# Will this change to a Trainium2 kernel pass its check?

The kernel runs 3 model parts in a row (gemma, jetmoe, whisper) on the 8 cores of one Trainium2 chip. It is written with Tile and Bass and kept as a source tree under src/, which a build step joins into one file. The check builds it, runs it in the instruction-level simulator with the race detector on, and compares the outputs with a reference. The source before the change passes.

## The change

~~~diff
--- a/src/common/exchange.py
+++ b/src/common/exchange.py
@@ -81,7 +81,7 @@
         self._sent()
         self.unread.append((lane, EVERY_PAIR, [src for _, src in every]))
         return Arrival(self, slot, EVERY_PAIR, [dst for dst, _ in every])
-    def root(self, place, src, landing, tracked=False, settle=False):
+    def root(self, place, src, landing, tracked=False):
         slot, lane, topology = self.arrivals.pop(0), None if tracked else self._lane(), self.net.topology
         self.unread_by_root += [] if tracked else [(lane, src)]
         for arm, rank in topology.arms(POOL):
@@ -93,9 +93,13 @@
             self.cc.remote_dma(
                 place(rank), src, remote_sem=slot, pid=root.pnc, routing_id=root.rid, dma_engine_mask=mask, **how
             )
-            for sent_on, source in self.unread_by_root if settle else ():
-                self.cc.wait_inc(sent_on, mask.bit_count(), acquire_for_writing=[source])
         self._sent()
+    def settle_root(self):
+        for arm, rank in self.net.topology.arms(POOL):
+            if rank:
+                count = self.net.topology.engines(arm, 0).bit_count()
+                for sent_on, source in self.unread_by_root:
+                    self.cc.wait_inc(sent_on, count, acquire_for_writing=[source])
     def _settle_oldest(self):
         lane, count, sources = self.unread.pop(0)
         self.cc.wait_inc(lane, count, acquire_for_writing=sources, block_collective=True)
--- a/src/common/plan.py
+++ b/src/common/plan.py
@@ -115,14 +115,14 @@
         "shared_rows": (6, 7),
         "gathered": (1, 2, 3, 4, 5, 7),
         "cut": ({"vector": 0, "scalar": 1}, {"vector": 2, "scalar": 3}, {"vector": 4}, {"scalar": 5}),
-        "turned": ((6, 7), (6, 7), (6, 7), (6, 7)),
-        "sums": ({"vector": 0, "scalar": 1}, {"vector": 2, "scalar": 3}, {"vector": 2}, {"scalar": 3}),
+        "turned": ((6, 7), (6, 7), (4, 5), (4, 5)),
+        "sums": ({"vector": 0, "scalar": 1}, {"vector": 2, "scalar": 3}, {"vector": 1}, {"scalar": 1}),
     },
     "whisper": {
-        "ln_rows": 5,
-        "b_qkv": 4,
-        "hT": (7, 5),
-        "x_own": 4,
+        "ln_rows": 3,
+        "b_qkv": 0,
+        "hT": (0, 2),
+        "x_own": 7,
         "qk": 6,
         "v": 7,
         "qkT": 5,
@@ -132,6 +132,8 @@
         "self_mix": 5,
         "memT": (0, 1),
         "kv": (2, 3, 4),
+        "memT_first": (0, 2),
+        "kv_first": (3, 4),
         "kv_last": (6, 7),
         "columns": (5, 6),
         "gram": 7,
--- a/src/jetmoe/combine.py
+++ b/src/jetmoe/combine.py
@@ -62,7 +62,7 @@
             return near[ts(rank % 2, OWN), rank // 2, :]
         return far[0][ts(rank - IN_SBUF[i], OWN), :]
     landing = [near[:], *(rows[:, :] for rows in far)]
-    k.ex.root(place, near[0:OWN, 0, :], landing, settle=i == len(BATCHES) - 1)
+    k.ex.root(place, near[0:OWN, 0, :], landing)
 def store(k, i):
     cols, n = batch_columns(i), IN_SBUF[i] * QOWN
     out = k.out[:, cols].rearrange("(b q) f -> b q f", b=TB)
--- a/src/jetmoe/down.py
+++ b/src/jetmoe/down.py
@@ -38,6 +38,11 @@
             mm = down_matmul(k, piece[:, ts(a * cols + c, P)], fb, blk)
             sems = [ends[blk]] if fb == NF - 1 and blk in ends else []
             p.signal(mm, *(sems + [p.freed] * ((a, c) == order[-1])))
+def windows(k, g, at, n):
+    if g < LAST:
+        return k.yw[:, at : at + n]
+    at -= k.yw.shape[1]
+    return k.yw_late[:, at : at + n]
 def cut_windows(k, p, g, name):
     if name not in CUT_BANKS[g]:
         return
@@ -47,13 +52,15 @@
     sums = SUMS.of_bank(k.bank[b], n)
     for c in range(N_CORES):
         src = sums[:, :, bass.ds(k.start_of[c], WIN)].rearrange("p a (u r) -> p a u r", u=2)
-        dst = k.yw[:, at : at + n, :, c, :]
+        dst = windows(k, g, at, n)[:, :, :, c, :]
         last = nc.vector.tensor_copy(dst, src) if name == "vector" else nc.scalar.copy(dst, src)
     last.then_inc(p.cut[g], 1)
 def turn_windows(k, p, g):
     nc, ident = k.nc, k.const.ident
     first, n = GROUPS[g]
-    nc.tensor.wait_ge(p.cut[g], len(CUT_BANKS[g]))
+    for other in range(N_GROUPS):
+        if other == g or other >= LAST and g >= LAST:
+            nc.tensor.wait_ge(p.cut[other], len(CUT_BANKS[other]))
     if g == 0:
         nc.tensor.wait_ge(p.sent, TB)
     elif TURN_BANKS[g] == TURN_BANKS[g - 1]:
@@ -61,7 +68,8 @@
     for u, b in enumerate(TURN_BANKS[g]):
         tb = k.bank[b][:].bitcast(BF16)
         for a in range(n):
-            mm = nc.tensor.transpose(tb[:, ts(a, P)], k.yw[:, first + a, u].rearrange("p s r -> p (s r)"), ident[:])
+            rows = windows(k, g, first + a, 1)[:, 0, u].rearrange("p s r -> p (s r)")
+            mm = nc.tensor.transpose(tb[:, ts(a, P)], rows, ident[:])
             p.signal(mm, *[p.turned[g]] * (a == n - 1))
 def copy_rows(k, p, g, name):
     u, width = ("vector", "scalar").index(name), GROUPS[g][1] * P
@@ -96,21 +104,21 @@
                 cut_windows(k, p, g, name)
                 copy_rows(k, p, g, name)
         k.nc.gpsimd.wait_ge(p.freed, SEND_BEHIND)
+def rest_section(k, p):
+    done = {(p.full[3], 1): [k.hid, k.bank[4], k.bank[5], *piece_slots(k, FIRST, len(DOWN))]}
+    with critical(k, "rest", done):
+        down_pieces(k, p, range(FIRST, len(DOWN)))
+def last_cuts_section(k, p):
+    with critical(k, "last_cuts", {(p.cut[2], 1): [k.bank[4], k.hT], (p.cut[3], 1): [k.bank[5], k.hT]}):
+        for name in ("vector", "scalar"):
+            for g in (2, 3):
+                cut_windows(k, p, g, name)
 def last_rows_section(k, p):
-    b = k.bank
-    done = {
-        (p.rows[3], 2): [k.y_send[LAST], k.yw, k.const.ident, b[6], b[7]],
-        (p.full[3], 1): [k.hid, *piece_slots(k, FIRST, len(DOWN))],
-        (p.cut[2], 1): [b[4]],
-        (p.cut[3], 1): [b[5]],
-    }
+    done = {(p.rows[3], 2): [k.y_send[LAST], k.hT, k.const.ident, k.bank[4], k.bank[5]]}
     with critical(k, "last_rows", done):
-        down_pieces(k, p, range(FIRST, len(DOWN)))
         for g in (2, 3):
             turn_windows(k, p, g)
         for name in ("vector", "scalar"):
             for g in (2, 3):
-                cut_windows(k, p, g, name)
-            for g in (2, 3):
                 copy_rows(k, p, g, name)
 
--- a/src/jetmoe/order.py
+++ b/src/jetmoe/order.py
@@ -8,7 +8,7 @@
     evacuate_gathered, evacuate_tile, gather_tile, norm_scale, slot_scales, slot_scales_prepare, sum_squares,
     transpose_tile,
 )
-from src.jetmoe.down import down_section, last_rows_section
+from src.jetmoe.down import down_section, last_cuts_section, last_rows_section, rest_section
 from src.jetmoe.loads import keep_own_rows, load_own_gates, load_shared
 from src.jetmoe.overflow import dense, load_flag, overflow_counts, overflow_flag, overflow_limits, overflow_product
 from src.jetmoe.plan import open_exchange, place_early, place_experts, place_routed, place_send, place_start
@@ -97,9 +97,13 @@
     k.map.free("sg", "hs_all")
     shared_rows_exchange(k)
     k.arrivals = [send_rows(k, i) for i in range(LAST)]
+def rest(k):
+    rest_section(k, k.p)
+    k.map.free(*(f"slot{i}" for i in range(RING)), "routed")
+def last_cuts(k):
+    last_cuts_section(k, k.p)
 def last_rows(k):
     last_rows_section(k, k.p)
-    k.map.free(*(f"slot{i}" for i in range(RING)), "routed")
     k.arrivals.append(send_rows(k, LAST))
 def collect_first(k):
     for i in range(LAST):
--- a/src/jetmoe/plan.py
+++ b/src/jetmoe/plan.py
@@ -2,7 +2,7 @@
 from src.common.ring import Ring
 from src.common.types import F32, I32, N_CORES, P
 from src.jetmoe.config import (
-    BATCHES, CAP, D, DSL, E, FSJ, FSL, IN_SBUF, ND, NF, N_BANKS, OWN, PIECE, RING, T, TB, batch_width,
+    BATCHES, CAP, D, DSL, E, FSJ, FSL, GROUPS, IN_SBUF, LAST, ND, NF, N_BANKS, OWN, PIECE, RING, T, TB, batch_width,
 )
 def place_gates(k):
     k.gates = k.map.tile("gates", "gates", [P, TB, E])
@@ -59,7 +59,10 @@
 def place_routed(k):
     k.map.free("xT")
     k.hid = k.map.tile("routed", "hid", [P, NF, CAP])
-    k.yw = k.map.tile("routed", "yw", [P, ND, 2, N_CORES, 16])
+    early = sum(GROUPS[LAST - 1])
+    k.yw = k.map.tile("routed", "yw", [P, early, 2, N_CORES, 16])
+    late = k.hT[:].rearrange("p j s -> p (j s)")[:, 0 : (ND - early) * 2 * N_CORES * 16]
+    k.yw_late = late.rearrange("p (a u c r) -> p a u c r", u=2, c=N_CORES, r=16)
 def place_send(k):
     k.map.free("shared")
     k.y_send = [k.map.tile("send", f"y_send{i}", [P, 2, batch_width(i)]) for i in range(len(BATCHES))]
--- a/src/schedule.py
+++ b/src/schedule.py
@@ -9,8 +9,8 @@
 from src.jetmoe.config import D as D_JETMOE, EARLY, LAST, OWN, RING, TB, batch_columns
 from src.jetmoe.loads import load_gates, load_ring, weight_pieces
 from src.jetmoe.order import (
-    begin_start, collect_first, end, fall_back, first_part, fourth_part, gate_projection, gather, last_rows, last_sums,
-    last_tiles, load_counts, rows, second_part, shared_tile, third_part, turn_half, up_projection,
+    begin_start, collect_first, end, fall_back, first_part, fourth_part, gate_projection, gather, last_cuts, last_rows,
+    last_sums, last_tiles, load_counts, rest, rows, second_part, shared_tile, third_part, turn_half, up_projection,
 )
 from src.jetmoe.plan import add_slots, place_gates, place_last_bank, place_ring
 from src.whisper.config import D as D_WHISPER
@@ -94,7 +94,7 @@
         sum_batch(j, i)
         hand_on(j, i)
     handed_on = j.last_sum
-    last_rows(j)
+    rest(j)
     spread_vectors(w)
     place_middle(w)
     load_second(w, handed_on)
@@ -102,15 +102,19 @@
     collect_first(j)
     background(w)
 def whisper(j, w):
+    def expert_layer_end():
+        last_sums(j)
+        end(j)
+        place_late(w)
     place_small(w)
-    first_norm(w, lambda: last_sums(j))
-    end(j)
-    place_late(w)
-    self_attention(w)
+    first_norm(w, lambda: last_cuts(j))
+    last_rows(j)
+    self_attention(w, expert_layer_end)
     first_residual(w)
     store(j, 0)
     queries(w)
     store(j, 1)
+    j.ex.settle_root()
     store(j, 2)
     cross_half(w)
     whisper_mlp(w)
--- a/src/whisper/cross_kv.py
+++ b/src/whisper/cross_kv.py
@@ -5,7 +5,7 @@
 from src.whisper.prologue import vector_units
 def transpose(k, f, half):
     def unit():
-        pt = k.map.bank("memT", [P, 5, P], BF16, turn=half)
+        pt = k.map.bank(k.mem_banks, [P, 5, P], BF16, turn=half)
         k.last = turn(k.nc, k.const.ident, [(pt[:, a, :], k.mem[f][:, 5 * half + a :: NK]) for a in range(5)])
         dst = k.memT[:, 5 * half : 5 * half + 5, ts(f, P)]
         return lambda: copy(k.nc, (DVE, ACT)[half], dst, pt[:])
@@ -60,7 +60,7 @@
 def reads(name, pending):
     return pending[0] == "T" and name[0] != "T" and pending[1] == name[1]
 def kv_units(k):
-    k.kv_banks, turns = "kv", count()
+    turns = count()
     def bank(shape):
         return k.map.bank(k.kv_banks, shape, turn=next(turns))
     units = vector_units(k, bank)
--- a/src/whisper/order.py
+++ b/src/whisper/order.py
@@ -26,25 +26,25 @@
     feature_columns(k, k.rowsA, k.lnA, k.map.bank("ln_rows", [P, NK, 2]))()
     qkv_bias(k)
 def background(k):
+    k.mem_banks, k.kv_banks = "memT_first", "kv_first"
     k.bg = Background(k, kv_units(k), reads)
     k.late = late_loads(k)
     k.middle = middle_loads(k)
 def first_norm(k, meanwhile):
     ln1_normalize(k)
-    k.bg.run("T00 T01")
-    k.warm(3, 4)
+    k.warm(4, 3)
     ln1_transpose(k)
+    k.warm(3, 3)
     meanwhile()
-    out = residual_columns(k)
     project_qkv(k, 0)
     project_qkv(k, 1)
-    out()
     evacuate_qk(k)
     swap_c(k)
     project_qkv(k, 2)
-def self_attention(k):
+def self_attention(k, meanwhile):
     run = k.bg.run
     self_transposes(k)
+    run("T00 T01")
     self_scores(k, 0)
     self_scores(k, 1)
     evacuate_v(k)
@@ -67,6 +67,9 @@
     k.warm(1, 4)
     self_mix_c(k)
     gather_mix_c(k)
+    residual_columns(k)()
+    meanwhile()
+    k.mem_banks, k.kv_banks = "memT", "kv"
     row_tables(k)
     clear_middle_head(k)
     run("K10 K11 T21")
~~~

## Review

The change moves the cuts of Jetmoe's groups 2 and 3 into Whisper's first norm, their turns behind it and their sums into self_attention, and aliases late windows onto k.hT. This look asks how src/schedule.py orders the calls around last_rows, first_norm, self_attention and the three stores.

~~~text
$ cat -n src/schedule.py | sed -n '80,150p'
80	    load_ring(j, RING, None)
81	    up_projection(j)
82	def jetmoe_to_whisper(j, w):
83	    def hand_on(k, i):
84	        cols = batch_columns(i)
85	        n = min(cols.stop, D_WHISPER) - cols.start
86	        if n > 0:
87	            to_everyone(k.ex, w.x_landing, slice(cols.start, cols.start + n), k.near[i][0:OWN:TB, 0, 0:n])
88	    rows(j)
89	    place_first(w)
90	    load_first(w)
91	    w.warm = Warm(w, j.warm.zeros)
92	    before_x(w)
93	    for i in range(LAST):
94	        sum_batch(j, i)
95	        hand_on(j, i)
96	    handed_on = j.last_sum
97	    last_rows(j)
98	    spread_vectors(w)
99	    place_middle(w)
100	    load_second(w, handed_on)
101	    open_exchange(w)
102	    collect_first(j)
103	    background(w)
104	def whisper(j, w):
105	    place_small(w)
106	    first_norm(w, lambda: last_sums(j))
107	    end(j)
108	    place_late(w)
109	    self_attention(w)
110	    first_residual(w)
111	    store(j, 0)
112	    queries(w)
113	    store(j, 1)
114	    store(j, 2)
115	    cross_half(w)
116	    whisper_mlp(w)
117	def run_program(g, j, w):
118	    gemma(g, j)
119	    gemma_to_jetmoe(g, j)
120	    jetmoe(g, j, w)
121	    jetmoe_to_whisper(j, w)
122	    whisper(j, w)
~~~

This look asks which engines cut, turn and copy the windows in src/jetmoe/down.py.

~~~text
$ cat -n src/jetmoe/down.py | sed -n '1,80p'
1	import concourse.bass as bass
2	from src.common.matmul import copy
3	from src.common.steps import critical, step
4	from src.common.types import ACT, BF16, DVE, N_CORES, P, ts
5	from src.jetmoe.config import (
6	    COMPLETE, CUT_BANKS, DOWN, DOWN_BANKS, GROUPS, LAST, NF, N_BANKS, N_GROUPS, N_PIECES, PER_BANK, SEND_BEHIND, SUMS, TB,
7	    TURN_BANKS, WIN, in_batch,
8	)
9	from src.jetmoe.routed import slots_matmul
10	from src.jetmoe.shared import shared_down_products, take_shared_rows
11	def down_place(blk):
12	    return next((b, blk - first) for b, (first, n) in enumerate(DOWN_BANKS) if first <= blk < first + n)
13	def down_matmul(k, w, fb, blk):
14	    b, slot = down_place(blk)
15	    return slots_matmul(
16	        k, SUMS.one(k.bank[b:], slot), w, k.hid[:, fb, :],
17	        first=fb == 0, start=fb == 0 and slot == 0, stop=fb == NF - 1,
18	    )
19	def down_order(n):
20	    _, rows, col, cols = DOWN[n]
21	    groups = [GROUPS[g] for g in range(N_GROUPS) if COMPLETE[g] == n]
22	    spans = [range(first - col, first - col + count) for first, count in groups] or [range(cols)]
23	    return [(a, c) for span in spans for a in range(rows) for c in span]
24	def see_hidden(k, p, banks):
25	    if banks > p.seen:
26	        k.nc.tensor.wait_ge(p.upped, banks)
27	        p.seen = banks
28	def down_pieces(k, p, pieces):
29	    for n in pieces:
30	        row, _, col, cols = DOWN[n]
31	        piece = k.ring.take(k.nc.tensor, 2 * N_PIECES + n)
32	        order = down_order(n)
33	        ends = {sum(GROUPS[g]) - 1: p.full[g] for g in range(N_GROUPS) if COMPLETE[g] == n}
34	        for a, c in order:
35	            fb, blk = row + a, col + c
36	            need = max(down_place(blk)[0], fb // PER_BANK) + 1
37	            see_hidden(k, p, need)
38	            mm = down_matmul(k, piece[:, ts(a * cols + c, P)], fb, blk)
39	            sems = [ends[blk]] if fb == NF - 1 and blk in ends else []
40	            p.signal(mm, *(sems + [p.freed] * ((a, c) == order[-1])))
41	def cut_windows(k, p, g, name):
42	    if name not in CUT_BANKS[g]:
43	        return
44	    nc, b = k.nc, CUT_BANKS[g][name]
45	    at, n = DOWN_BANKS[b]
46	    getattr(nc, name).wait_ge(p.full[g], 1)
47	    sums = SUMS.of_bank(k.bank[b], n)
48	    for c in range(N_CORES):
49	        src = sums[:, :, bass.ds(k.start_of[c], WIN)].rearrange("p a (u r) -> p a u r", u=2)
50	        dst = k.yw[:, at : at + n, :, c, :]
51	        last = nc.vector.tensor_copy(dst, src) if name == "vector" else nc.scalar.copy(dst, src)
52	    last.then_inc(p.cut[g], 1)
53	def turn_windows(k, p, g):
54	    nc, ident = k.nc, k.const.ident
55	    first, n = GROUPS[g]
56	    nc.tensor.wait_ge(p.cut[g], len(CUT_BANKS[g]))
57	    if g == 0:
58	        nc.tensor.wait_ge(p.sent, TB)
59	    elif TURN_BANKS[g] == TURN_BANKS[g - 1]:
60	        nc.tensor.wait_ge(p.rows[g - 1], 2)
61	    for u, b in enumerate(TURN_BANKS[g]):
62	        tb = k.bank[b][:].bitcast(BF16)
63	        for a in range(n):
64	            mm = nc.tensor.transpose(tb[:, ts(a, P)], k.yw[:, first + a, u].rearrange("p s r -> p (s r)"), ident[:])
65	            p.signal(mm, *[p.turned[g]] * (a == n - 1))
66	def copy_rows(k, p, g, name):
67	    u, width = ("vector", "scalar").index(name), GROUPS[g][1] * P
68	    i, at = in_batch(g)
69	    src, dst = k.bank[TURN_BANKS[g][u]][:].bitcast(BF16)[:, 0:width], k.y_send[i][:, u, at : at + width]
70	    step(getattr(k.nc, name), [(p.turned[g], u + 1)], lambda: copy(k.nc, (DVE, ACT)[u], dst, src), p.rows[g])
71	FIRST = COMPLETE[1] + 1
72	SHARED_BEHIND = {n: n - 1 for n in range(1, TB + 1)}
73	TURN_BEHIND = COMPLETE[0] + 2
74	def piece_slots(k, first, end):
75	    return k.ring.holding(2 * N_PIECES + first, 2 * N_PIECES + end)
76	def down_section(k, p):
77	    b = k.bank
78	    done = {
79	        (p.sent, TB): [k.s_send, k.hs_all, k.wsd],
80	        (p.rows[0], 2): [k.y_send[0], b[0], b[1]],
~~~

down.py lines 41 to 70 show vector and scalar cutting and copying, tensor turning. Before the change, last_rows is to cut, turn and copy groups 2 and 3. This look asks what tiles down_section releases and how the old last_rows_section lists its tiles.

~~~text
$ cat -n src/jetmoe/down.py | sed -n '76,125p'
76	def down_section(k, p):
77	    b = k.bank
78	    done = {
79	        (p.sent, TB): [k.s_send, k.hs_all, k.wsd],
80	        (p.rows[0], 2): [k.y_send[0], b[0], b[1]],
81	        (p.rows[1], 2): [k.y_send[1], b[2], b[3], b[6], b[7], k.yw, k.const.ident],
82	        (p.full[1], 1): [b[4], b[5], k.hid, *piece_slots(k, 0, FIRST)],
83	    }
84	    with critical(k, "down", done):
85	        for n in range(FIRST):
86	            down_pieces(k, p, [n])
87	            if n in SHARED_BEHIND:
88	                see_hidden(k, p, N_BANKS)
89	                shared_down_products(k, p, SHARED_BEHIND[n])
90	            if n == TURN_BEHIND:
91	                turn_windows(k, p, 0)
92	        turn_windows(k, p, 1)
93	        take_shared_rows(k, p)
94	        for name in ("vector", "scalar"):
95	            for g in (0, 1):
96	                cut_windows(k, p, g, name)
97	                copy_rows(k, p, g, name)
98	        k.nc.gpsimd.wait_ge(p.freed, SEND_BEHIND)
99	def last_rows_section(k, p):
100	    b = k.bank
101	    done = {
102	        (p.rows[3], 2): [k.y_send[LAST], k.yw, k.const.ident, b[6], b[7]],
103	        (p.full[3], 1): [k.hid, *piece_slots(k, FIRST, len(DOWN))],
104	        (p.cut[2], 1): [b[4]],
105	        (p.cut[3], 1): [b[5]],
106	    }
107	    with critical(k, "last_rows", done):
108	        down_pieces(k, p, range(FIRST, len(DOWN)))
109	        for g in (2, 3):
110	            turn_windows(k, p, g)
111	        for name in ("vector", "scalar"):
112	            for g in (2, 3):
113	                cut_windows(k, p, g, name)
114	            for g in (2, 3):
115	                copy_rows(k, p, g, name)
~~~

down.py lines 99 to 115 show bank 4 and 5 released by p.cut[2] and p.cut[3], banks 6 and 7 by p.rows[3]. This look asks for the complete lines of src/jetmoe/config.py around the names that place the windows in banks.

~~~text
$ cat -n src/jetmoe/config.py | sed -n '1,80p'
1	from src.common.matmul import Accumulators
2	from src.common.plan import BANKS
3	from src.common.types import EIGHT, N_CORES, P
4	T = 512
5	TB = T // P
6	D = 2048
7	ND = D // P
8	E = 8
9	F = 2816
10	NF = F // P
11	FS = 1408
12	FSL = FS // N_CORES
13	FSA, FSB = P, FSL - P
14	FSJ = FSL // 16
15	DSL = D // N_CORES
16	OWN = T // N_CORES
17	QOWN = OWN // TB
18	EPS = 1e-5
19	CAP = 168
20	WIN = 32
21	STRIDE = 170
22	PER_BANK = 3
23	SUMS = Accumulators(PER_BANK, CAP, STRIDE)
24	N_BANKS = 8
25	UNIT = 2048
26	PIECE = 2 * UNIT
27	N_PIECES = ND * F // PIECE
28	BLOCKS_PER_PIECE = PIECE // P
29	RING = 11
30	EARLY = 5
31	BLOCKS_BEFORE = 11
32	GROUPS = ((0, 6), (6, 4), (10, 3), (13, 3))
33	N_GROUPS = len(GROUPS)
34	DOWN_BANKS = ((0, 3), (3, 3), (6, 2), (8, 2), (10, 3), (13, 3))
35	CUT_BANKS, TURN_BANKS, SUM_BANKS = (BANKS["jetmoe"][name] for name in ("cut", "turned", "sums"))
36	BATCHES = ((0,), (1,), (2, 3))
37	LAST = 2
38	IN_SBUF = (2, 4, 8)
39	DOWN = (
40	    [(r, 2, 0, 16) for r in range(0, 10, 2)]
41	    + [(r, 4, 0, 6) for r in range(10, 22, 4)]
42	    + [(r, 6, 6, 4) for r in range(10, 22, 6)]
43	    + [(r, 4, 10, 6) for r in range(10, 22, 4)]
44	)
45	COMPLETE = (7, 9, 12, 12)
46	SEND_BEHIND = 2 * N_PIECES + COMPLETE[1]
47	def input_shard_spec():
48	    return {
49	        "w_gate": (EIGHT, None, None),
50	        "w_up": (EIGHT, None, None),
51	        "w_down": (EIGHT, None, None),
52	        "w_sg": (None, EIGHT),
53	        "w_su": (None, EIGHT),
54	        "w_sd": (None, EIGHT),
55	    }
56	def batch_columns(i):
57	    first, (last, n) = GROUPS[BATCHES[i][0]][0], GROUPS[BATCHES[i][-1]]
58	    return slice(first * P, (last + n) * P)
59	def batch_width(i):
60	    return batch_columns(i).stop - batch_columns(i).start
61	def in_batch(g):
62	    i = next(i for i, groups in enumerate(BATCHES) if g in groups)
63	    return i, GROUPS[g][0] * P - batch_columns(i).start
~~~

The "turned" entry of BANKS decides which turns share a bank (config.py line 35). This look asks which banks src/common/plan.py gives to each use.

~~~text
$ cat -n src/common/plan.py | sed -n '78,157p'
78	    "late2": _on("arrive", 0, 8192),
79	}
80	PLAN = {"all": _ALL, "gemma": _GEMMA, "jetmoe": _JETMOE, "whisper": _WHISPER}
81	BANKS = {
82	    "gemma": {
83	        "xT": (0, 1, 6),
84	        "k": 2,
85	        "v": 3,
86	        "q": (4, 5),
87	        "rot": 7,
88	        "scores": 6,
89	        "pT": 1,
90	        "mix": 7,
91	        "g_a2": 0,
92	        "g_m2": 2,
93	        "y": (2, 3),
94	        "row_y": 1,
95	        "row_x": 7,
96	        "row_z": 0,
97	        "sum_y": 0,
98	        "sum_x": 6,
99	        "sum_z": 0,
100	        "x1T": 0,
101	        "r2": 6,
102	        "w_gate": (4, 2),
103	        "w_up": (5, 3),
104	        "w_gate_section": (0, 2, 4),
105	        "w_up_section": (1, 3, 5),
106	        "y2": (6, 7),
107	    },
108	    "jetmoe": {
109	        "route": 5,
110	        "weigh": 4,
111	        "all": tuple(range(N_BANKS)),
112	        "x_turned": 6,
113	        "shared": 0,
114	        "shared_turned": 6,
115	        "shared_rows": (6, 7),
116	        "gathered": (1, 2, 3, 4, 5, 7),
117	        "cut": ({"vector": 0, "scalar": 1}, {"vector": 2, "scalar": 3}, {"vector": 4}, {"scalar": 5}),
118	        "turned": ((6, 7), (6, 7), (6, 7), (6, 7)),
119	        "sums": ({"vector": 0, "scalar": 1}, {"vector": 2, "scalar": 3}, {"vector": 2}, {"scalar": 3}),
120	    },
121	    "whisper": {
122	        "ln_rows": 5,
123	        "b_qkv": 4,
124	        "hT": (7, 5),
125	        "x_own": 4,
126	        "qk": 6,
127	        "v": 7,
128	        "qkT": 5,
129	        "qkcT": 7,
130	        "self_scores": (6, 5, 7),
131	        "self_pT": 6,
132	        "self_mix": 5,
133	        "memT": (0, 1),
134	        "kv": (2, 3, 4),
135	        "kv_last": (6, 7),
136	        "columns": (5, 6),
137	        "gram": 7,
138	        "cq_rows": 0,
139	        "cq_gb": 5,
140	        "cq": 7,
141	        "cqT": 7,
142	        "cqcT": 5,
143	        "cross_scores": (0, 3),
144	        "cross_pT": (0, 1, 3, 4),
145	        "norm": 0,
146	        "cross_mix": (2, 5),
147	        "upgb": 4,
148	        "x2T": 7,
149	        "up": (0, 1, 2, 3, 4),
150	        "spread3": 6,
151	        "down": (7, 5, 0),
152	        "reduce": 4,
153	    },
154	}
~~~

config.py gives group 2 blocks 10 to 12 and group 3 blocks 13 to 15, and the new plan puts their sums both in bank 1. This look asks how src/jetmoe/combine.py uses the sum banks, the arrivals and ex.root.

~~~text
$ cat -n src/jetmoe/combine.py | sed -n '1,80p'
1	from src.common.exchange import dealt
2	from src.common.handover import store_on_root
3	from src.common.matmul import copy, product, turn_out
4	from src.common.types import ACT, ALU, BF16, DVE, F32, P, SP, ts
5	from src.jetmoe.config import BATCHES, CAP, E, GROUPS, IN_SBUF, OWN, QOWN, SUM_BANKS, TB, WIN, batch_columns, in_batch
6	def owned_mask(k):
7	    k.mask_own = k.map.tile("route", "mask_own", [OWN, E], BF16)
8	    k.nc.vector.tensor_scalar(k.mask_own[:], k.gates_own[:], 0.0, None, ALU.not_equal)
9	def owned_products(k):
10	    for i, (lhsT, rhs) in enumerate(((k.own_before[:], k.total[:]), (k.lower[0:OWN, 0:OWN], k.mask_own[:]))):
11	        product(k.nc, k.route_ps[0:OWN, 32 + i * E : 32 + (i + 1) * E], lhsT, rhs)
12	def owned_positions(k):
13	    k.own_pos = k.map.tile("route", "own_pos", [OWN, 2, E], F32)
14	    copy(k.nc, DVE, k.own_pos[:].rearrange("m a e -> m (a e)"), k.route_ps[0:OWN, 32 : 32 + 2 * E])
15	def weigh_rows(k):
16	    nc, tile = k.nc, k.map.tile
17	    ext, loc, r1, weight = (tile("route", name, [OWN, E], F32) for name in ("ext", "loc", "r1", "weight"))
18	    nc.vector.tensor_scalar(ext[:], k.own_pos[:, 0, :], float(CAP - WIN), 0.0, ALU.subtract, ALU.max)
19	    nc.vector.tensor_tensor(loc[:], k.own_pos[:, 1, :], ext[:], ALU.add)
20	    nc.vector.scalar_tensor_tensor(r1[:], loc[:], 1.0, k.mask_own[:], ALU.add, ALU.mult)
21	    copy(nc, DVE, weight[:], k.gates_own[:])
22	    k.q = tile("route", "q", [OWN, 2, E, 16], BF16)
23	    index = k.iota1[0:OWN, 0:WIN].rearrange("p (u r) -> p u r", u=2)
24	    for e in range(E):
25	        nc.vector.tensor_scalar(
26	            k.q[:, :, e, :], index, r1[:, e : e + 1], weight[:, e : e + 1], ALU.is_equal, ALU.mult
27	        )
28	def weigh_turn(k):
29	    turn_out(k, "weigh", ACT, k.weigh[:], [k.q[:, u].rearrange("p e r -> p (e r)") for u in range(2)])
30	def send_rows(k, i):
31	    return k.ex.everyone(k.y_recv[i][:], k.y_send[i][:], tracked=i == 0, **dealt(2))
32	def sum_places(k, g):
33	    width, (_, at) = GROUPS[g][1] * P // len(SUM_BANKS[g]), in_batch(g)
34	    for n, (name, b) in enumerate(SUM_BANKS[g].items()):
35	        yield slice(at + n * width, at + (n + 1) * width), k.bank[b][0:OWN, 0:width], name
36	def start_sums(k, g):
37	    at = batch_columns(in_batch(g)[0]).start
38	    for cols, ob, _ in sum_places(k, g):
39	        sx = k.sx[:, at + cols.start : at + cols.stop]
40	        k.nc.tensor.matmul(ob, k.pair[:], sx, start=True, stop=False, skip_group_check=True)
41	def finish_sums(k, g):
42	    rows = k.y_recv[in_batch(g)[0]]
43	    for cols, ob, _ in sum_places(k, g):
44	        for u in range(2):
45	            k.nc.tensor.matmul(
46	                ob, k.weigh[:, u, :], rows[:, u, cols], start=False, stop=u == 1, skip_group_check=True
47	            )
48	def copy_sums(k, g):
49	    for cols, ob, name in sum_places(k, g):
50	        k.last_sum = copy(k.nc, DVE if name == "vector" else ACT, k.near[in_batch(g)[0]][0:OWN, 0, cols], ob)
51	def sum_batch(k, i):
52	    for g in BATCHES[i]:
53	        start_sums(k, g)
54	    k.arrivals[i].wait()
55	    for g in BATCHES[i]:
56	        finish_sums(k, g)
57	        copy_sums(k, g)
58	def collect(k, i):
59	    near, far = k.near[i], k.far[i]
60	    def place(rank):
61	        if rank < IN_SBUF[i]:
62	            return near[ts(rank % 2, OWN), rank // 2, :]
63	        return far[0][ts(rank - IN_SBUF[i], OWN), :]
64	    landing = [near[:], *(rows[:, :] for rows in far)]
65	    k.ex.root(place, near[0:OWN, 0, :], landing, settle=i == len(BATCHES) - 1)
66	def store(k, i):
67	    cols, n = batch_columns(i), IN_SBUF[i] * QOWN
68	    out = k.out[:, cols].rearrange("(b q) f -> b q f", b=TB)
69	    near = [(out[b, 0:n, :].rearrange("(a q) f -> q a f", q=2 * QOWN), k.near[i][b:P:TB, :, :]) for b in range(TB)]
70	    far = [(out[:, n:P, :], rows[:, :].rearrange("(q b) f -> b q f", b=TB)) for rows in k.far[i]]
71	    store_on_root(k, {SP: near + far})
~~~

combine.py lines 32 to 57 start both groups of batch 2 before finishing either, each from column 0. This look asks for the order functions around last_rows, collect_first, last_sums and end in src/jetmoe/order.py.

~~~text
$ cat -n src/jetmoe/order.py | sed -n '60,135p'
60	    k.hs.append(shared_activate(k, b))
61	def load_counts(k):
62	    load_slots_in_use(k)
63	    load_flag(k)
64	def last_tiles(k):
65	    last = TB - 1
66	    k.tc.mark_branch_hint_location("dense", "LikelyTaken", engines=FETCHING)
67	    gather(k, last)
68	    turn_half(k, last, 0)
69	    norm_scale(k, last)
70	    shared_tile(k, last - 1)
71	    slot_scales_prepare(k)
72	    turn_half(k, last, 1)
73	    slot_scales(k)
74	    evacuate_gathered(k, (ND - 1, *range(0, 4)))
75	    shared_products(k, last)
76	    evacuate_gathered(k, range(4, BLOCKS_BEFORE))
77	    for b in range(last):
78	        shared_turn(k, b, k.hs[b])
79	    keep_own_rows(k)
80	def fall_back(k):
81	    with k.tc.If(k.overflows > 0, label="dense"):
82	        dense(k)
83	def gate_projection(k, *hand_over):
84	    place_experts(k)
85	    k.p = Pipeline(k)
86	    open_exchange(k, *hand_over)
87	    gate_section(k, k.p)
88	def up_projection(k):
89	    arrivals = shared_gather(k)
90	    place_routed(k)
91	    up_section(k, k.p)
92	    for arrival in arrivals:
93	        arrival.wait()
94	    place_send(k)
95	def rows(k):
96	    down_section(k, k.p)
97	    k.map.free("sg", "hs_all")
98	    shared_rows_exchange(k)
99	    k.arrivals = [send_rows(k, i) for i in range(LAST)]
100	def last_rows(k):
101	    last_rows_section(k, k.p)
102	    k.map.free(*(f"slot{i}" for i in range(RING)), "routed")
103	    k.arrivals.append(send_rows(k, LAST))
104	def collect_first(k):
105	    for i in range(LAST):
106	        collect(k, i)
107	def last_sums(k):
108	    sum_batch(k, LAST)
109	    collect(k, LAST)
110	def end(k):
111	    k.ex.settle()
112	    k.map.free("rows", "early", "send", "arrive")
~~~

This look asks which tiles place_routed, place_send and open_exchange of src/jetmoe/plan.py place and free, and how long hT lives.

~~~text
$ cat -n src/jetmoe/plan.py | sed -n '1,80p'
1	from src.common.arena import Space
2	from src.common.ring import Ring
3	from src.common.types import F32, I32, N_CORES, P
4	from src.jetmoe.config import (
5	    BATCHES, CAP, D, DSL, E, FSJ, FSL, IN_SBUF, ND, NF, N_BANKS, OWN, PIECE, RING, T, TB, batch_width,
6	)
7	def place_gates(k):
8	    k.gates = k.map.tile("gates", "gates", [P, TB, E])
9	    k.gT16 = k.map.tile("gates", "gT16", [P, ND])
10	def place_early(k):
11	    m: Space = k.map
12	    k.ws = m.tile("shared", "ws", [P, 2, ND, FSL])
13	    k.wsd = m.tile("shared", "wsd", [P, FSJ, DSL])
14	    k.gates_own = m.tile("early", "gates_own", [OWN, E])
15	    k.lower = m.tile("early", "lower", [P, P])
16	    k.iota1 = m.tile("early", "iota1", [P, CAP], F32)
17	    k.before = m.tile("early", "before", [P, E + 1])
18	    k.pair = m.tile("early", "pair", [P, OWN])
19	    k.is_mine = m.tile("early", "is_mine", [P, E], F32)
20	    k.total = m.tile("early", "total", [P, E])
21	    k.gT = m.tile("early", "gT", [P, ND], F32)
22	    k.pos1 = m.tile("early", "pos1", [P, TB, E], F32)
23	    k.pick = m.tile("early", "pick", [P, TB, CAP])
24	    k.starts = m.tile("early", "starts", [1, E + 1], I32)
25	    k.weigh = m.tile("early", "weigh", [P, 2, OWN])
26	    k.groups = m.tile("early", "groups", [P, N_CORES + 1])
27	    k.limit = m.tile("early", "limit", [N_CORES + 1, 1], F32)
28	    k.flag = m.tile("early", "flag", [1, 1], I32)
29	    k.ssq = m.tile("early", "ssq", [P, TB], F32)
30	    k.rstd = m.tile("early", "rstd", [P, TB], F32)
31	def place_ring(k):
32	    k.ring = Ring(k.sems, RING)
33	def add_slots(k, end):
34	    for n in range(len(k.ring.slots), end):
35	        k.ring.slots.append(k.map.tile(f"slot{n}", f"slot{n}", [P, PIECE]))
36	def place_start(k):
37	    m = k.map
38	    k.xT = m.tile("xT", "xT", [P, ND, T])
39	    k.sx = m.tile("rows", "sx", [P, D])
40	    k.hT = m.tile("rows", "hT", [P, ND, CAP])
41	    k.hsT = m.tile("rows", "hsT", [P, 2, T])
42	    k.s_send = m.tile("rows", "s_send", [P, TB, DSL])
43	    k.slot_rstd = m.tile("rows", "slot_rstd", [P, CAP], F32)
44	    k.hs_last = m.tile("rows", "hs_last", [P, FSL])
45	    k.sg_last = m.tile("rows", "sg_last", [P, FSL], F32)
46	    k.bank = [None, *(m.bank("all", [P, 512], turn=i) for i in range(1, N_BANKS))]
47	def place_last_bank(k):
48	    k.bank[0] = k.map.bank("all", [P, 512])
49	def place_experts(k):
50	    m = k.map
51	    k.hs_all = m.tile("hs_all", "hs_all", [P, FSJ, T])
52	    k.y_recv = [m.tile("arrive", f"y_recv{i}", [P, 2, batch_width(i)]) for i in range(len(BATCHES))]
53	    k.near, k.far = [], []
54	    for i, in_sbuf in enumerate(IN_SBUF):
55	        n, rows = batch_width(i), T - in_sbuf * OWN
56	        k.near.append(m.tile("near", f"near{i}", [P, in_sbuf // 2, n]))
57	        k.far.append([k.nc.dram_tensor(f"far{i}", [rows, n], k.near[i].dtype)] if rows else [])
58	    k.sg = m.tile("sg", "sg", [P, NF, CAP], F32)
59	def place_routed(k):
60	    k.map.free("xT")
61	    k.hid = k.map.tile("routed", "hid", [P, NF, CAP])
62	    k.yw = k.map.tile("routed", "yw", [P, ND, 2, N_CORES, 16])
63	def place_send(k):
64	    k.map.free("shared")
65	    k.y_send = [k.map.tile("send", f"y_send{i}", [P, 2, batch_width(i)]) for i in range(len(BATCHES))]
66	def open_exchange(k, *hand_over):
67	    landing = [k.hs_all, k.sx[0:OWN, :], *k.y_recv, *k.near, *(far for fars in k.far for far in fars), *hand_over]
68	    k.ex = k.net.open(landing, sends=3 + 2 * len(BATCHES) + len(hand_over) * 2, lanes=7)
~~~

jetmoe/plan.py lines 39 to 40 put sx and hT in rows, and line 112 of jetmoe/order.py frees rows in end. This look asks for the up section's done list in src/, which decides whether the late windows may be written over jetmoe's hT, and for every other use of hT.

~~~text
$ grep -rnE '\.hT\b|critical\(k, |"dense_|\.sx\b' src
src/jetmoe/dispatch.py:8:    junk = k.hT[:].rearrange("p j s -> p (j s)")[:, 0:D]
src/jetmoe/dispatch.py:51:            k.hT[:, j, :], gather_place(k, j), k.gT[:, j : j + 1], k.slot_rstd[:], ALU.mult, ALU.mult
src/jetmoe/down.py:84:    with critical(k, "down", done):
src/jetmoe/down.py:107:    with critical(k, "last_rows", done):
src/jetmoe/overflow.py:39:    mine = tile("dense_w", "dense_mine", [P, TB, E], F32)
src/jetmoe/overflow.py:42:    weight = tile("temp", "dense_weight", [P, TB], F32)
src/jetmoe/overflow.py:44:    wide = tile("dense_w", "dense_rstd", [P, T], F32)
src/jetmoe/overflow.py:52:    w = [tile("dense_w", f"dense_{name}", [P, ND, P]) for name in ("gate", "up")]
src/jetmoe/overflow.py:53:    act, up = (tile("dense_w", name, [P, T], F32) for name in ("dense_act", "dense_mult"))
src/jetmoe/overflow.py:55:        with k.tc.For_i(0, HALF, name=f"dense_hidden{half}") as f:
src/jetmoe/overflow.py:64:    w = tile("dense_w", "dense_down", [P, NF, CHUNK])
src/jetmoe/overflow.py:65:    rows = [tile("dense_w", f"dense_rows{n}", [P, CHUNK], F32) for n in range(2)]
src/jetmoe/overflow.py:67:    with k.tc.For_i(0, D // CHUNK, name="dense_down") as c:
src/jetmoe/overflow.py:78:    part = nc.dram_tensor("dense_part", [T, D], F32)
src/jetmoe/overflow.py:79:    mine = nc.dram_tensor("dense_mine_rows", [OWN, D], F32)
src/jetmoe/overflow.py:80:    hid = [m.tile(region, region, [P, HALF, T], BF16) for region in ("dense_a", "dense_b")]
src/jetmoe/overflow.py:81:    weight, wide = dense_scales(k, m.tile("dense_w", "dense_diag", [P, P], F32)[:])
src/jetmoe/overflow.py:83:    m.free("dense_w")
src/jetmoe/overflow.py:85:    m.free("dense_w")
src/jetmoe/overflow.py:87:    own = m.tile("dense_w", "dense_own", [P, D], F32)
src/jetmoe/overflow.py:89:    sx = k.sx[OWN:P, :]
src/jetmoe/overflow.py:92:    m.free("dense_w", "dense_a", "dense_b")
src/jetmoe/shared.py:60:    sx = k.sx[0:OWN, :].rearrange("m (r f) -> m r f", r=N_CORES)
src/jetmoe/plan.py:39:    k.sx = m.tile("rows", "sx", [P, D])
src/jetmoe/plan.py:40:    k.hT = m.tile("rows", "hT", [P, ND, CAP])
src/jetmoe/plan.py:67:    landing = [k.hs_all, k.sx[0:OWN, :], *k.y_recv, *k.near, *(far for fars in k.far for far in fars), *hand_over]
src/jetmoe/routed.py:37:                k, SUMS.one(k.bank, f), w, k.hT[:, j, :],
src/jetmoe/routed.py:70:    used = [k.hsT, k.hs_last, k.sg_last, k.rstd, k.const.ident, k.sg, k.hT, k.gT, k.slot_rstd, *k.bank]
src/jetmoe/routed.py:71:    with critical(k, "gate", {(p.tile3, 4): used + slots}):
src/jetmoe/routed.py:82:    done = {(p.started, 1): [k.hid, *k.bank, *slots], (p.upped, N_BANKS): [k.sg, k.hT]}
src/jetmoe/routed.py:83:    with critical(k, "up", done):
src/jetmoe/loads.py:22:            k.nc.gpsimd.dma_start(out=k.sx[OWN + b : P : TB, :], in_=k.x[b][ts(rank, QOWN), :])
src/jetmoe/combine.py:39:        sx = k.sx[:, at + cols.start : at + cols.stop]
src/whisper/mlp.py:73:    with critical(k, "whisper_down", done):
src/whisper/plan.py:54:    k.hT = m.tile("small", "hT", [P, NK, T])
src/whisper/self_attn.py:12:    accumulate(k.nc, ps, [(k.hT[:, a, :], k.w_qkv[n][:, a, :]) for a in range(NK)])
src/whisper/layer_norm.py:25:        affine(k.nc, DVE if a < 6 else ACT, k.hT[:, a, :], places[a], k.lnA[:, a, 0:1], k.lnA[:, a, 1:2])
src/gemma/mlp.py:37:    with critical(k, f"gate_up{n}", done):
src/gemma/plan.py:45:    k.sx, k.sx_eps, k.ra = (m.tile("work", name, [P, NT], F32) for name in ("sx", "sx_eps", "ra"))
src/gemma/qkv.py:17:    square_sum(k.nc, k.x[t][:], k.sx[:, t : t + 1], k.junk_x[:], ROOT_D)
(45 lines in all)
~~~

Batch 2 sums both lie in bank 1 after the change. This look asks how Space in src/common/arena.py turns a tuple of banks and a turn into one bank, and what free releases.

~~~text
$ cat -n src/common/arena.py | sed -n '37,60p'
37	class Space:
38	    def __init__(self, arena, layer):
39	        self.arena, self.layer = arena, layer
40	    def tile(self, region, name, shape, dtype=BF16):
41	        return self.arena.tile(self.layer, region, name, shape, dtype)
42	    def tiles(self, region, specs):
43	        return {name: self.tile(region, name, *spec) for name, *spec in specs}
44	    def free(self, *regions):
45	        for region in regions:
46	            del self.arena.claims[self.layer, region]
47	    def banks(self, what):
48	        return BANKS[self.layer][what]
49	    def bank(self, what, shape, dtype=F32, turn=0):
50	        bank = BANKS[self.layer].get(what, what)
51	        bank = bank[turn % len(bank)] if isinstance(bank, tuple) else bank
52	        return self.arena.bank(self.layer, bank, shape, dtype, what)
~~~

arena.py lines 49 to 52 return one bank per turn; after the change the matmuls of both batch 2 sums use k.bank[1] directly. This look asks whether the sections of src/whisper/cross_kv.py use more than the two banks of kv_first before the last sums, and which units touch bank 1.

~~~text
$ cat -n src/whisper/cross_kv.py | sed -n '1,80p'
1	from itertools import count
2	from src.common.matmul import accumulate, affine, copy, turn
3	from src.common.types import ACT, ALU, BF16, DVE, P, ts
4	from src.whisper.config import HF, NF, NK
5	from src.whisper.prologue import vector_units
6	def transpose(k, f, half):
7	    def unit():
8	        pt = k.map.bank("memT", [P, 5, P], BF16, turn=half)
9	        k.last = turn(k.nc, k.const.ident, [(pt[:, a, :], k.mem[f][:, 5 * half + a :: NK]) for a in range(5)])
10	        dst = k.memT[:, 5 * half : 5 * half + 5, ts(f, P)]
11	        return lambda: copy(k.nc, (DVE, ACT)[half], dst, pt[:])
12	    return unit
13	def k_heads(k, f, n, bank):
14	    cell = {}
15	    dst, bias = k.kn[:, HF * n + 128 * f : HF * n + 128 * f + 128], k.b_ckf[:, n : n + 1]
16	    cols = slice(192 * n, 192 * n + 128)
17	    def multiply(half):
18	        pairs = [(k.w_ck[half][:, a, cols], k.memT[:, 5 * half + a, ts(f, P)]) for a in range(5)]
19	        k.last = accumulate(k.nc, cell["ps"][:], pairs, first=half == 0, last=half == 1)
20	    def first():
21	        cell["ps"] = bank([P, P])
22	        multiply(0)
23	    def second():
24	        multiply(1)
25	        ps = cell["ps"]
26	        if n == 0:
27	            return lambda: k.nc.vector.tensor_scalar(out=dst, in0=ps[:], scalar1=bias, scalar2=None, op0=ALU.add)
28	        return lambda: affine(k.nc, ACT, dst, ps[:], 1.0, bias)
29	    def whole():
30	        first()
31	        return second()
32	    return first, second, whole
33	def k_middle(k, f, bank):
34	    def unit():
35	        ps = bank([P, P])
36	        for a in range(NK):
37	            for b in range(2):
38	                k.nc.tensor.matmul(
39	                    ps[64 * b : 64 * b + 64, :], lhsT=k.w_ck[a // 5][:, a % 5, 128:192],
40	                    rhs=k.memT[:, a, ts(f + b, P)], start=a == 0, stop=a == NK - 1,
41	                )
42	        def out():
43	            for b in range(2):
44	                half = slice(64 * b, 64 * b + 64)
45	                affine(k.nc, ACT, k.kco[0:64, ts(f + b, P)], ps[half, :], 1.0, k.b_ckf[half, 2:3])
46	        return out
47	    return unit
48	def v_frames(k, f, bank):
49	    cell = {}
50	    def pairs(half):
51	        return [(k.memT[:, 5 * half + a, ts(f, P)], k.w_cv[half][:, a, :]) for a in range(5)]
52	    def first():
53	        cell["ps"] = bank([P, 320])
54	        k.last = accumulate(k.nc, cell["ps"][:], pairs(0), last=False)
55	    def second():
56	        ps = cell["ps"]
57	        k.last = accumulate(k.nc, ps[:], pairs(1), first=False)
58	        return lambda: k.nc.vector.tensor_tensor(out=k.vn[:, f, :], in0=ps[:], in1=k.b_cvb[:], op=ALU.add)
59	    return first, second
60	def reads(name, pending):
61	    return pending[0] == "T" and name[0] != "T" and pending[1] == name[1]
62	def kv_units(k):
63	    k.kv_banks, turns = "kv", count()
64	    def bank(shape):
65	        return k.map.bank(k.kv_banks, shape, turn=next(turns))
66	    units = vector_units(k, bank)
67	    for f in range(NF):
68	        v = v_frames(k, f, bank)
69	        for n in range(2):
70	            units[f"T{f}{n}"] = transpose(k, f, n)
71	            for part, unit in zip(("a", "b", ""), k_heads(k, f, n, bank)):
72	                units[f"K{f}{n}{part}"] = unit
73	            units[f"V{f}{n}"] = v[n]
74	        if f % 2 == 0:
75	            units[f"M{f}"] = k_middle(k, f, bank)
76	    return units
77	def swap_k(k, lo, hi):
78	    at = slice(128 * lo, 128 * hi)
79	    def moves(par):
80	        other = (1 - par) * HF
~~~

After the change cross_kv.py lines 8 and 65 take banks from mem_banks and kv_banks, so (0, 2) and (3, 4) leave bank 1 to jetmoe. The run is to show whether wrong values come out.

## Verdict

1. The change moves the last cuts, turns and sums later, puts late windows in jetmoe's hT, turns groups 2 and 3 in banks 4 and 5, and sums both in bank 1.
2. hT: routed.py line 82 releases it at p.upped; the done maps of last_cuts_section and last_rows_section list it; rows is freed in end, before place_late. Late windows need 6*2*8*16 = 1536 elements of 16*168 = 2688. Closed.
3. Turning over banks 4 and 5: turn_windows waits for p.cut[2] and p.cut[3], and group 3 for p.rows[2]. Closed.
4. Bank 1: memT_first (0, 2) and kv_first (3, 4) leave it free until the last sums. Closed for other holders.
5. Lanes: to_everyone and topology were not read; settle_root is likely safe, but open. The order of collectives was not read fully either.
6. Heaviest: sum_places (combine.py 32 to 35) takes the bank's columns as 0:width for every group, here with width 384, so groups 2 and 3 both use bank[1][0:OWN, 0:384]. sum_batch (51 to 57) starts both before finishing either. Before, banks 2 and 3 kept them apart. Now group 3's start overwrites group 2's sx product. Group 2 comes out as sx3 + y2, group 3 as sx3 + y2 + y3. All matmuls are on the tensor engine, in order, on one tile, with skip_group_check=True, so likely neither race nor refusal. It fires: wrong values.

Forecast: wrong values.

## The check

~~~text
tile_stack_gemma_jetmoe_whisper_b.py: 50 modules, 3264 lines
Relative error of output 0 in the simulator: 7.878e-03
Relative error of output 1 in the simulator: 6.039e-01
Relative error of output 2 in the simulator: 1.002e-02
E   AssertionError: relative error 6.039081e-01 > 2e-2 in output 1
E   assert 0.6039081090640962 < 0.02
1 failed
~~~

## Finding the cause

The output names relative error 6.039e-01 in output 1 and no race or refusal, as expected. The changed plan gives bank 1 to the sums of both groups. The run is to show whether summing the two groups one after the other cures output 1.

The message names output 1, relative error 0.6039 against 0.02. plan.py now gives "sums" of groups 2 and 3 as {"vector": 1} and {"scalar": 1}. In combine.py sum_places gives each group a width of 3*128 = 384 columns from column 0 of the bank, so both use k.bank[1][0:OWN, 0:384]. sum_batch ran start_sums for both groups before finish_sums for either: group 3's start=True matmul overwrote group 2's sx product, group 2 was copied out as sx3 + y2, and group 3 went on adding to the same columns, sx3 + y2 + y3. skip_group_check=True keeps this silent. Before the change banks 2 and 3 held the two sums. On partitions 0:OWN the two groups need 2*384 = 768 columns and the bank has 512; the patch lets them take it in turn.

~~~diff
--- a/src/jetmoe/combine.py
+++ b/src/jetmoe/combine.py
@@ -49,10 +49,11 @@
     for cols, ob, name in sum_places(k, g):
         k.last_sum = copy(k.nc, DVE if name == "vector" else ACT, k.near[in_batch(g)[0]][0:OWN, 0, cols], ob)
 def sum_batch(k, i):
-    for g in BATCHES[i]:
-        start_sums(k, g)
+    start_sums(k, BATCHES[i][0])
     k.arrivals[i].wait()
     for g in BATCHES[i]:
+        if g != BATCHES[i][0]:
+            start_sums(k, g)
         finish_sums(k, g)
         copy_sums(k, g)
 def collect(k, i):
~~~

The kernel likely passes. Group 3's start matmul comes after group 2's copy out of bank 1 in program order, and Tile likely orders the overwrite behind that read. Output 1 should likely fall to about the 1e-2 of the others, with outputs 0 and 2 nearly unchanged.

~~~text
tile_stack_gemma_jetmoe_whisper_b.py: 50 modules, 3265 lines
Relative error of output 0 in the simulator: 7.878e-03
Relative error of output 1 in the simulator: 8.921e-03
Relative error of output 2 in the simulator: 1.002e-02
1 passed
~~~

The fix was run again with one part left out at a time (lines of the changed kernel):
- src/jetmoe/combine.py:52: needed; without it: E   AssertionError: relative error 5.952040e-01 > 2e-2 in output 1
- src/jetmoe/combine.py:56: needed; without it: E   AssertionError: relative error 6.038164e-01 > 2e-2 in output 1

## Why

In src/common/plan.py the change gave jetmoe's "sums" bank 1 for both group 2 and group 3. In src/jetmoe/combine.py, sum_places gives each of them columns 0 to 383 of its bank, and sum_batch called start_sums for both before finish_sums for either, so group 3's start=True matmul replaced group 2's sx product. That kernel failed with relative error 6.039e-01 in output 1. With group 3 started after group 2's copy_sums, it passed at 8.921e-03. No run printed the two groups' columns separately. In these runs, two sums both begun on the same columns of one bank before either was copied out failed, while separate banks for them before the change, and one bank used in turn after the fix, held.

Read before the verdict: src/schedule.py:80-150, src/jetmoe/down.py:1-80, src/jetmoe/down.py:76-125, src/jetmoe/config.py:1-80, src/common/plan.py:78-157, src/jetmoe/combine.py:1-80, src/jetmoe/order.py:60-135, src/jetmoe/plan.py:1-80, src/common/arena.py:37-60, src/whisper/cross_kv.py:1-80.
